# Will this change to a Trainium2 kernel pass its check?

The kernel runs 3 model parts in a row (pythia, gemma, granited) on the 8 cores of one Trainium2 chip. It is written with Tile and Bass and kept as a source tree under src/, which a build step joins into one file. The check builds it, runs it in the instruction-level simulator with the race detector on, and compares the outputs with a reference. The source before the change passes.

## The change

~~~diff
--- a/src/common/exchange.py
+++ b/src/common/exchange.py
@@ -94,13 +94,12 @@
             mask = [e for e in range(16) if TO_ROOT[rank // 4] >> e & 1]
             return [(0, 1 << e, slot(rank)[n * i : n * i + n], src[n * i : n * i + n]) for i, e in enumerate(mask)]
         self.direct(sends, dst, n)
-    def all_gather(self, dst, src, rows, packets):
-        self.direct(
-            lambda rank, chip: [
-                (to, 1 << engine, dst(rank, half), src(half))
-                for to in range(N_CORES)
-                for half, engine in enumerate(BY_XOR[chip[to].pnc ^ chip[rank].pnc])
-            ],
-            rows, packets,
-        )
+    def all_gather(self, halves, landing, packets):
+        def sends(rank, chip):
+            pairs = [(to, BY_XOR[chip[to].pnc ^ chip[rank].pnc]) for to in range(N_CORES)]
+            return [(to, 1 << e, *half) for to, two in pairs for e, half in zip(two, halves(rank))]
+        self.direct(sends, landing, packets)
+def row_halves(place, src):
+    n = src.shape[0] // 2
+    return lambda rank: [(place(rank, rows), src[rows]) for rows in (slice(0, n), slice(n, 2 * n))]
 
--- a/src/common/norms.py
+++ b/src/common/norms.py
@@ -11,8 +11,6 @@
 def rstd_sqrt(k, out, root, mean, eps):
     k.nc.scalar.activation(root, mean, ACTF.Sqrt, bias=k.consts.column(eps)[:])
     k.nc.vector.reciprocal(out, root)
-def sum_shares(nc, out, shares, eps, junk):
-    nc.vector.tensor_scalar(out=junk, in0=shares, scalar1=1.0, scalar2=eps, op0=ALU.mult, op1=ALU.add, accum_out=out)
 def gain(nc, engine, out, values, scale, bias=None):
     if engine == "s":
         if bias is None:
--- a/src/common/plan.py
+++ b/src/common/plan.py
@@ -22,10 +22,8 @@
         **stack(0, hid3=18432, hid0=18432, hid2=18432, hid1=18432),
         **stack(116736, h2=18432, w1=24576, w2=24576),
         **stack(190240, x1T=4096, mlp=8288, tok=928, first=2176, xs=2304, x1=2656),
-        **stack(116736, y2=13920, x_next=4096),
         **stack(135168, down1=8064),
-        **stack(151424, last=4768),
-        **stack(159744, x1_all=24576),
+        **stack(159744, out=24576),
     },
     "granited": {
         **stack(0, gu01=16384, xm=2048, q0=12288, act=6144, gu00=16384, small=2048, o0=8192, q1=8192, gain=2048),
@@ -46,9 +44,9 @@
     "pythia: y, gemma: w_qkv first xT wo wr w0 qkv mixT q low att xs",
     "gemma: wo wr w0 h2 mixT low x1T mlp tok first xs x1 w2",
     "gemma: hid3 hid0 hid2 hid1 wo wr w0 h2 w1 w2 low x1T mlp tok first xs x1, shared: shared",
-    "gemma: hid1 hid2 hid3 wo wr w0 y2 x_next down1 last x1_all tok first xs x1, granited: q0 k0 const",
-    "gemma: hid2 hid3 wo wr w0 y2 x_next down1 last x1_all tok first xs x1, granited: q0 k0 o0 v0 const",
-    "gemma: hid3 wo wr w0 y2 down1 last x1_all tok first xs x1, granited: q0 k0 o0 v0 gu00 xt act small gain const",
+    "gemma: hid1 hid2 hid3 wo w0 down1 out tok first xs x1, granited: q0 k0 const",
+    "gemma: hid2 hid3 wo w0 down1 out tok first xs x1, granited: q0 k0 o0 v0 const",
+    "gemma: hid3 wo w0 down1 out tok first xs x1, granited: q0 k0 o0 v0 gu00 xt act small gain kv0 const",
     "granited: gu01 xm q0 act gu00 small o0 q1 gain gu10 gu11 d00 d01 d10 d11 recv2 k0 v1 k1 o1 kv1 rows const recv,"
     "shared: shared",
 )
@@ -61,7 +59,7 @@
     "gemma": {
         "xT": (0, 1, 6), "k": (2,), "v": (3,), "rot": (7,), "q": (4, 5), "scores": (6,), "probs": (1,), "mix": (7,),
         "gain": (7, 2), "warm": (4, 5, 5, 5), "row": (1,), "y": (2, 3), "mean_y": (0,), "mean_x": (6,), "x1T": (0, 7),
-        "r2": (6,), "unit": (4, 5, 2, 3), "unit_relay": (2, 3, 4, 5, 0, 1), "down": (6, 7), "last": (7, 0),
+        "r2": (6,), "unit": (4, 5, 2, 3), "unit_relay": (2, 3, 4, 5, 0, 1), "down": (6, 7), "mean_z": (0,),
     },
     "granited": {"s": (6,), "kt": (5, 0), "mm": (1, 2, 3), "small": (4,)},
 }
--- a/src/gemma/config.py
+++ b/src/gemma/config.py
@@ -12,7 +12,6 @@
 ROOT_D = 1.0 / 48.0
 CAP = 50.0
 SCORE = 0.0625 / CAP
-WORDS = COLS // 2 + 1
 def input_shard_spec():
     return {
         "w_q": (None, ALL),
--- a/src/gemma/down.py
+++ b/src/gemma/down.py
@@ -1,85 +1,45 @@
-from src.common.base import BF16, F32, P
-from src.common.exchange import open_block
+from src.common.base import F32, P
+from src.common.exchange import open_block, row_halves
 from src.common.handover import store
 from src.common.matmul import accumulate
-from src.common.norms import rstd_pow, square_sum, sum_shares
 from src.common.vector import add_scaled, times
-from src.gemma.config import COLS, D, EPS, NG, NT, ROOT_D
+from src.gemma.config import COLS, D, NG, NT
 from src.gemma.consts import row_gain
+from src.gemma.oproj import my_share, scale, share
 from src.gemma.plan import allocate_down
 ORDER = [(r, g, j) for some in (range(6), (6, 7)) for g in range(NG) for r in some for j in range(3)]
-def product(k, t, use, cols):
-    y = k.bank(use, [P, cols.stop - cols.start])
-    accumulate(k.nc, y[:], [(k.hid[t, g][:, r, j, :], k.w_down[9 * r + 3 * g + j][:, cols]) for r, g, j in ORDER])
-    return y
-def evacuate(k, y, cols, out):
-    words = (cols.stop - cols.start) // 2
-    square_sum(k.nc, y[:], k.junk[:, 0 : 2 * words], ROOT_D, out[:, words : words + 1])
-    k.last_part = times(k.nc, out.bitcast(BF16)[:, 0 : 2 * words], y[:], k.g_m2[:, cols])
-def down_tile(k, t):
-    cols = slice(0, COLS)
-    evacuate(k, product(k, t, "down", cols), cols, k.y2_mine[t][:])
-def down_last(k, t):
-    for h in range(2):
-        cols = slice(h * COLS // 2, (h + 1) * COLS // 2)
-        part = k.y2_mine[t][:, h, :]
-        evacuate(k, product(k, t, "last", cols), cols, part)
-        k.ex_out.root(k.y2_last, part, lambda r: k.y2_last[:, r, h, :])
-def rms(k, dst, shares, scratch):
-    n = shares.shape[1]
-    sum_shares(k.nc, scratch[:, 0:1], shares, EPS, scratch[:, 1 : n + 1])
-    rstd_pow(k, dst, scratch[:, 0:1])
-def output_scale(k, t):
-    rms(k, k.tok[t]["r"][:, 4:5], k.y2[t][:, :, COLS // 2], k.tok[t]["sum2"])
+def product(k, t):
+    z = k.bank("down", [P, COLS])
+    accumulate(k.nc, z[:], [(k.hid[t, g][:, r, j, :], k.w_down[9 * r + 3 * g + j]) for r, g, j in ORDER])
+    my_share(k, t, "z", z[:])
+    k.last_part = times(k.nc, k.zg[t % 2][:], z[:], k.g_m2[:])
 def finish(k, t):
-    y2 = k.y2[t][:].bitcast(BF16)[:, :, 0:COLS]
-    add_scaled(k.nc, k.out_tile[t % 2][:], y2, k.tok[t]["r"][:, 4:5], k.x1_all[t][:])
+    add_scaled(k.nc, k.out_mine[t][:], k.zg[t % 2][:], scale(k, t, "z"), k.x1[:, t, :])
+    rows = k.out_rows[t]
+    if t:
+        k.ex_out.root(rows, k.out_mine[t][:], lambda rank: rows[:, rank, :])
+    else:
+        k.ex_out.all_gather(row_halves(lambda rank, part: rows[part, rank, :], k.out_mine[t]), rows, 32)
 def store_tile(k, t):
-    store(k, k.nc.sync, slice(P * t, P * t + P), slice(0, D), k.out_tile[t % 2][:].rearrange("p r c -> p (r c)"))
-def finish_last(k, t):
-    nc, half, rows, r = k.nc, COLS // 2, slice(P * t, P * t + P), k.tok[t]["r"][:, 4:5]
-    got = k.y2_last[:].rearrange("p r h c -> p (r h) c")
-    rms(k, r, got[:, :, half // 2], k.sum_last)
-    y2 = got.bitcast(BF16)[:, :, 0:half]
-    o, x1 = (tile[:].rearrange("p r (h c) -> p (r h) c", h=2) for tile in (k.out_tile[t % 2], k.x1_all[t]))
-    nc.scalar.mul(o[:, 10:16, :], y2[:, 10:16, :], r)
-    for a, b, queue in ((0, 6, nc.sync), (10, 16, nc.scalar), (6, 10, nc.sync)):
-        if a == 10:
-            nc.vector.tensor_add(o[:, a:b, :], o[:, a:b, :], x1[:, a:b, :])
-        else:
-            add_scaled(nc, o[:, a:b, :], y2[:, a:b, :], r, x1[:, a:b, :])
-        store(k, queue, rows, slice(half * a, half * b), o[:, a:b, :].rearrange("p r c -> p (r c)"))
-def gather_rows(k, dst, src):
-    rows = lambda half: slice(64 * half, 64 * half + 64)
-    k.ex_out.all_gather(lambda rank, half: dst[rows(half), rank, :], lambda half: src[rows(half)], dst, 32)
-def send_x1(k, t):
-    gather_rows(k, k.x1_all[t], k.x1[:, t, :])
+    store(k, k.nc.sync, slice(P * t, P * t + P), slice(0, D), k.out_rows[t][:].rearrange("p r c -> p (r c)"))
 def next_rows(k):
-    x = k.map.tile("x_next", "x_next", [32, 2048])
-    k.nc.vector.tensor_copy(x[:], k.out_tile[0][0:32].rearrange("p r c -> p (r c)")[:, 0:2048])
-    return x
+    return k.out_rows[0][0:32].rearrange("p r c -> p (r c)")[:, 0:2048]
 def down(k):
     allocate_down(k)
     k.map.free("xs")
     k.g_m2 = row_gain(k, k.map.tile("xs", "g_m2", [P, COLS], F32), 1)
-    k.nc.scalar.memzero(k.y2_last[:])
-    k.ex_out = open_block(k, "gemma_out", [*k.y2, *k.x1_all, k.y2_last], 9, 6)
-    send_x1(k, 0)
-    for t in range(NT - 1):
-        down_tile(k, t)
-        gather_rows(k, k.y2[t], k.y2_mine[t])
-        send_x1(k, t + 1)
+    k.ex_out = open_block(k, "gemma_out", [k.rows["z"], *k.out_rows], 2 * NT, 6)
+    for t in range(NT):
+        product(k, t)
+        share(k, t, "z")
         if t:
-            output_scale(k, t - 1)
             finish(k, t - 1)
-        if t == 0:
+        else:
             k.ex_hid.settle()
         yield
-    down_last(k, NT - 1)
-def finish_all(k):
-    output_scale(k, NT - 2)
-    finish(k, NT - 2)
-    store_tile(k, NT - 2)
-    finish_last(k, NT - 1)
+def finish_last(k):
+    finish(k, NT - 1)
+    for t in range(2, NT):
+        store_tile(k, t)
     k.ex_out.settle()
 
--- a/src/gemma/oproj.py
+++ b/src/gemma/oproj.py
@@ -3,32 +3,35 @@
 from src.common.norms import gain, rstd_pow, square_sum
 from src.common.vector import add_scaled, times
 from src.gemma.config import COLS, EPS, ROOT_D
-def my_share(k, t, i, values):
+MEANS = "yxz"
+def my_share(k, t, n, values):
+    i = MEANS.index(n)
     square_sum(k.nc, values, k.junk[:, 0 : values.shape[1]], ROOT_D, k.tok[t]["mine"][:, i : i + 1])
 def share(k, t, n):
-    nc, i = k.nc, "yx".index(n)
+    nc, i = k.nc, MEANS.index(n)
     ps = k.bank("row", [1, P])
     nc.tensor.matmul(ps[:], k.tok[t]["mine"][:, i : i + 1], k.consts.ident32[:], start=True, stop=True)
     row = k.row[n][32 * t : 32 * t + 1, :]
     k.last_row = nc.scalar.copy(row, ps[:])
-    k.ex_mix.everyone(k.rows[n][32 * t : 32 * t + 8, :], row, "R p q -> S (R p) q")
+    block = k.ex_out if n == "z" else k.ex_mix
+    block.everyone(k.rows[n][32 * t : 32 * t + 8, :], row, "R p q -> S (R p) q")
 def output_projection(k, t):
     y = k.bank("y", [P, COLS])
     yield from accumulating(k.nc, y[:], [(k.mixT[t][:, i // 2, i % 2, :], k.wo[:, i, :]) for i in range(16)], (7,))
-    my_share(k, t, 0, y[:])
+    my_share(k, t, "y", y[:])
     times(k.nc, k.yg[t][:], y[:], k.g_a2[:])
 def scale(k, t, n):
     nc, eight = k.nc, slice(32 * t, 32 * t + 8)
     ps = k.bank("mean_" + n, [P, 1])
     nc.tensor.matmul(ps[:], k.rows[n][eight, :], k.consts.ones32[eight, 0:1], start=True, stop=True)
-    r = k.tok[t]["r"][:, 2 * "yx".index(n) : 2 * "yx".index(n) + 2]
+    r = k.tok[t]["r"][:, 2 * MEANS.index(n) : 2 * MEANS.index(n) + 2]
     nc.vector.tensor_scalar_add(r[:, 0:1], ps[:], EPS)
     rstd_pow(k, r[:, 1:2], r[:, 0:1])
     return r[:, 1:2]
 def residual(k, t):
     r = scale(k, t, "y")
     add_scaled(k.nc, k.x1[:, t, :], k.yg[t][:], r, k.xs[:, t, :])
-    my_share(k, t, 1, k.x1[:, t, :])
+    my_share(k, t, "x", k.x1[:, t, :])
 def mlp_input(k, t):
     nc = k.nc
     main = k.x1[:, t, 0:256].rearrange("p (m j) -> p j m", j=2)
--- a/src/gemma/plan.py
+++ b/src/gemma/plan.py
@@ -1,7 +1,7 @@
 from src.common.arena import Map
 from src.common.base import F32, N_CORES, P
 from src.common.layer import Layer
-from src.gemma.config import COLS, D, HD, KD, NG, NT, T, WORDS
+from src.gemma.config import COLS, D, HD, KD, NG, NT, T
 def begin(program, ins, out):
     k = Layer(program, Map(program.arena, "gemma"), ins, out)
     m, k.w_down, k.hid = k.map, [], {}
@@ -60,7 +60,6 @@
     k.tok = [
         {
             "mine": m.tile("tok", f"mine{t}", [P, 8], F32),
-            "sum2": m.tile("tok", f"sum2_{t}", [P, 9], F32),
             "r": m.tile("tok", f"r{t}", [P, 8], F32),
         }
         for t in range(NT)
@@ -80,12 +79,8 @@
             k.hid[t, g] = k.map.tile(f"hid{t}", f"hid{t}{g}", [P, N_CORES, 3, P])
 def allocate_down(k):
     m = k.map
-    m.free("wr")
-    k.y2 = m.tiles("y2", "y2_", NT - 1, [P, N_CORES, WORDS], F32)
-    k.x1_all = m.tiles("x1_all", "x1_", NT, [P, N_CORES, COLS])
-    k.y2_mine = m.tiles("x1_all", "y2_mine", NT - 1, [P, WORDS], F32)
-    k.y2_mine.append(m.tile("x1_all", "y2_mine3", [P, 2, COLS // 4 + 1], F32))
-    k.out_tile = m.tiles("wr", "out", 2, [P, N_CORES, COLS])
-    k.y2_last = m.tile("last", "y2_last", [P, N_CORES, 2, COLS // 4 + 1], F32)
-    k.sum_last = m.tile("last", "sum_last", [P, 2 * N_CORES + 1], F32)
+    k.out_rows = m.tiles("out", "out_rows", NT, [P, N_CORES, COLS])
+    k.out_mine = m.tiles("out", "out_mine", NT, [P, COLS])
+    k.zg = m.tiles("out", "zg", 2, [P, COLS], F32)
+    k.row["z"], k.rows["z"] = m.tile("out", "row_z", [P, P], F32), m.tile("out", "rows_z", [P, P], F32)
 
--- a/src/granited/attention.py
+++ b/src/granited/attention.py
@@ -115,6 +115,6 @@
     v.tensor_copy(send[:].rearrange("p g0 (g1 b) -> p g0 g1 b", g1=2), mt[:].rearrange("p (b g1 g0) -> p g0 g1 b", g1=2, g0=2))
     k.loads.advance(gate)
     mg = k.recv["mg", l % 2]
-    k.ex.all_gather(lambda rank, half: mg[64 * half : 64 * half + 64, rank, :], lambda half: send[:, half, :], mg, 32)
+    k.ex.all_gather(lambda rank: [(mg[64 * g0 : 64 * g0 + 64, rank, :], send[:, g0, :]) for g0 in range(2)], mg, 32)
     return mg
 
--- a/src/granited/layers.py
+++ b/src/granited/layers.py
@@ -16,7 +16,7 @@
 def take_input(k, x):
     own_columns(k, k.nc.scalar, k.nc.scalar.copy, k.own[:], x, OWN)
     k.gains = transpose_rows(k, k.gain_rows[:], "const", "gains")
-    k.xt = transpose_rows(k, x[:], "xt", "xt_in")
+    k.xt = transpose_rows(k, x, "xt", "xt_in")
     k.gain_a = gain_tile(k, "g_a", 0)
 def first_layer(k, meanwhile):
     k.nc.scalar.preload_act_table(ACTF.Sqrt)
--- a/src/granited/mlp.py
+++ b/src/granited/mlp.py
@@ -1,4 +1,5 @@
 from src.common.base import ACTF, ALU, BF16, F32
+from src.common.exchange import row_halves
 from src.granited.attention import act
 from src.granited.config import BATCH, KCH, LAYERS
 from src.granited.loads import of
@@ -35,11 +36,9 @@
     send = k.map.turn("act", "h_send", [128, 128])
     v.tensor_copy(send[:], ht[:])
     hg = k.recv["hg", l % 2]
-    k.ex.all_gather(
-        lambda rank, half: hg[32 * (rank % 4) + 16 * half : 32 * (rank % 4) + 16 * half + 16, rank // 4, :],
-        lambda half: send[64 * half : 64 * half + 64, :],
-        hg, 32,
-    )
+    at = lambda rank, row: 32 * (rank % 4) + row // 4
+    place = lambda rank, rows: hg[at(rank, rows.start) : at(rank, rows.stop), rank // 4, :]
+    k.ex.all_gather(row_halves(place, send), hg, 32)
     return hg
 def down(k, l, hg):
     ps = k.bank("mm", [128, 2, BATCH])
--- a/src/granited/residual.py
+++ b/src/granited/residual.py
@@ -1,4 +1,5 @@
 from src.common.base import BF16, F32
+from src.common.exchange import row_halves
 from src.common.handover import store
 from src.common.matmul import accumulate, transposes
 from src.common.vector import add_scaled
@@ -21,11 +22,8 @@
     send = k.map.turn("act", "x_send", [128, 2 * BATCH])
     flat = lambda t: t[:].rearrange("p a b -> p (a b)")
     add_scaled(k.nc, send[:], flat(ps), 0.5, flat(xr))
-    k.ex.all_gather(
-        lambda rank, half: dst[16 * rank + 8 * half : 16 * rank + 8 * half + 8].rearrange("p c b -> p (c b)"),
-        lambda half: send[64 * half : 64 * half + 64, :],
-        dst, 32,
-    )
+    place = lambda rank, rows: dst[16 * rank + rows.start // 8 : 16 * rank + rows.stop // 8].rearrange("p c b -> p (c b)")
+    k.ex.all_gather(row_halves(place, send), dst, 32)
     new = k.map.turn("recv2", "xr", [128, 2, BATCH], F32)
     add_scaled(k.nc, new[:], ps[:], 0.5, xr[:])
     return new
@@ -39,10 +37,6 @@
     nc.vector.tensor_copy(fin[:], rows[:].rearrange("b p m -> b m p"))
     fin = fin[:].rearrange("b m p -> b (m p)")
     out = k.recv["out", 0]
-    k.ex.all_gather(
-        lambda rank, half: out[16 * half : 16 * half + 16, OWN * rank : OWN * rank + OWN],
-        lambda half: fin[16 * half : 16 * half + 16, :],
-        out, 16,
-    )
+    k.ex.all_gather(row_halves(lambda rank, rows: out[rows, OWN * rank : OWN * rank + OWN], fin), out, 16)
     store(k, nc.sync, slice(0, BATCH), slice(0, D), out[:])
 
--- a/src/schedule.py
+++ b/src/schedule.py
@@ -2,7 +2,7 @@
 from src.common.relay import Relay
 from src.gemma import loads as gemma_loads
 from src.gemma import plan as gemma_plan
-from src.gemma.down import down, finish_all, next_rows, store_tile
+from src.gemma.down import down, finish_last, next_rows, store_tile
 from src.gemma.gate_up import later_groups
 from src.gemma.heads import attention, first_pair, first_tile, k_and_v, open_kv, second_pair
 from src.gemma.middle import first_group, output_projections
@@ -60,15 +60,14 @@
     constants(k)
     run(tiles, 1)
     k.loads.advance(g.last_part)
-    x = next_rows(g)
     store_tile(g, 0)
     run(tiles, 1)
     k.loads.advance(g.last_part)
     store_tile(g, 1)
     run(tiles)
     k.loads.advance(g.last_part)
-    take_input(k, x)
-    first_layer(k, lambda: finish_all(g))
+    take_input(k, next_rows(g))
+    first_layer(k, lambda: finish_last(g))
     return k
 def schedule(program, ins, outs):
     p = pythia_stages(program, ins["pythia"], outs[0])
~~~

## Review

The diff rewrites all_gather in src/common/exchange.py and opens gemma_out with 2 * NT and 6 over new tiles. This look, taken from that hunk, asks what those two numbers mean and how everyone and settle order their sends.

~~~text
$ cat -n src/common/exchange.py | sed -n '1,80p'
1	import concourse.bass as bass
2	from src.common.base import GROUP, N_CORES
3	from src.common.routes import BY_XOR, TO_ROOT, arms, engines, route
4	RING = 59
5	class Exchange:
6	    def __init__(self, tc):
7	        self.tc, self.blocks = tc, []
8	def open_block(k, name, outs, arrivals, lanes, pile=False):
9	    blocks = k.exchange.blocks
10	    blocks.append(Block(k.exchange.tc, name, outs, arrivals, lanes, pile, first=not blocks))
11	    return blocks[-1]
12	class Block:
13	    def __init__(self, tc, name, outs, arrivals, lanes, pile, first):
14	        self.tc, self.pile = tc, pile
15	        n = RING if first else arrivals + lanes
16	        self.block = tc.collective(replica_groups=GROUP, shared_outs=[o[:] for o in outs], sems=n, stream=name)
17	        self.cc = self.block.__enter__()
18	        slots = list(self.cc.sems)[n - arrivals - lanes :]
19	        self.arrivals, self.lanes = slots[:arrivals], slots[arrivals:]
20	        self.unread = []
21	        self.expected = {}
22	    def arrival(self):
23	        sem = self.arrivals.pop(0)
24	        self.expected[id(sem)] = 0
25	        return sem
26	    def landed(self, sem, acquire):
27	        return self.cc.wait_inc(sem, self.expected.pop(id(sem)), acquire=[a[:] for a in acquire])
28	    def turn(self):
29	        self.lanes.append(self.lanes.pop(0))
30	    def _lane(self):
31	        lane = self.lanes[0]
32	        if not self.pile:
33	            self.turn()
34	            while any(u[0] is lane for u in self.unread):
35	                self.settle_oldest()
36	        return lane
37	    def settle_oldest(self):
38	        lane = self.unread[0][0]
39	        mine = [u for u in self.unread if u[0] is lane]
40	        self.unread = [u for u in self.unread if u[0] is not lane]
41	        count = sum(u[1] for u in mine)
42	        self.cc.wait_inc(lane, count, acquire_for_writing=[u[2] for u in mine], block_collective=True)
43	    def settle(self, keep=0):
44	        while len(self.unread) > keep:
45	            self.settle_oldest()
46	    def release(self, tile):
47	        while any(u[2].tensor.name == tile[:].tensor.name for u in self.unread):
48	            self.settle_oldest()
49	    def _sent(self, lane, count, src):
50	        if self.block is not None:
51	            self.block.__exit__(None, None, None)
52	            self.block = None
53	        self.unread.append((lane, count, src))
54	    def broadcast(self, dst, src, to=None, **pattern):
55	        arrived, lane = to or self.arrivals.pop(0), self._lane()
56	        inc = self.cc.remote_dma_broadcast_einops(dst, src, remote_sem=arrived, local_sem=lane, **pattern)
57	        self._sent(lane, self.tc.nc.gpsimd.remote_dma_broadcast_local_sem_inc, src)
58	        if to is None:
59	            self.cc.wait_inc(arrived, inc, acquire=[dst])
60	        else:
61	            self.expected[id(to)] += inc
62	    def everyone(self, dst, src, pattern):
63	        self.broadcast(dst, src, repeat=pattern)
64	    def direct(self, sends, landing, packets=None):
65	        arrived, lane = self.arrivals.pop(0), self._lane()
66	        due = []
67	        for rank, chip in arms(self.tc):
68	            if not due:
69	                all_sends = [(r, to, mask) for r in range(N_CORES) for to, mask, *_ in sends(r, chip)]
70	                due = [sum(engines(route(chip[r], chip[to], m)) for r, to, m in all_sends if to == me) for me in range(N_CORES)]
71	            transfers = []
72	            for to, mask, dst, src in sends(rank, chip):
73	                there = bass.Dst(dst, rid=chip[to].rid, pnc=chip[to].pnc, write_sem=arrived.sem)
74	                how = dict(dma_engine_mask=route(chip[rank], chip[to], mask))
75	                if packets is None:
76	                    transfers.append(bass.RemoteDMATransfer(srcs=[src], dsts=[there], **how))
77	                else:
78	                    form = bass.DmaForm("packet", rows=packets)
79	                    transfers.append(bass.RemoteDMATransfer(pieces=[([bass.Src(src)], [there])], forms=[form], **how))
80	            self.cc.remote_dma_fused(transfers, local_sem=lane)
~~~

Lines 13-20 and 54-59 show that the numbers count arrival semaphores and lanes, and lines 49-53 that the block's entry closes at its first send. The end of direct was not shown. This look, following the hunk further, asks what direct waits for and acquires, and how root addresses receivers.

~~~text
$ cat -n src/common/exchange.py | sed -n '80,108p'
80	            self.cc.remote_dma_fused(transfers, local_sem=lane)
81	            own = sum(engines(t.dma_engine_mask) for t in transfers)
82	            if len(set(due)) > 1 and due[rank]:
83	                self.cc.wait_inc(arrived, due[rank], acquire=[landing[:]])
84	        self._sent(lane, own, src)
85	        if len(set(due)) == 1:
86	            return self.cc.wait_inc(arrived, due[0], acquire=[landing[:]])
87	    def to_mate(self, dst, src, landing):
88	        self.direct(lambda rank, chip: [(rank ^ 1, None, dst(rank), src(rank))], landing)
89	    def pair(self, slots, src, landing):
90	        self.direct(lambda rank, chip: [(to, m, slots[rank & 1], src) for to, m in ((rank ^ 1, 0x00FF), (rank, 0xFF00))], landing)
91	    def root(self, dst, src, slot):
92	        n = src.shape[0] // 8
93	        def sends(rank, chip):
94	            mask = [e for e in range(16) if TO_ROOT[rank // 4] >> e & 1]
95	            return [(0, 1 << e, slot(rank)[n * i : n * i + n], src[n * i : n * i + n]) for i, e in enumerate(mask)]
96	        self.direct(sends, dst, n)
97	    def all_gather(self, dst, src, rows, packets):
98	        self.direct(
99	            lambda rank, chip: [
100	                (to, 1 << engine, dst(rank, half), src(half))
101	                for to in range(N_CORES)
102	                for half, engine in enumerate(BY_XOR[chip[to].pnc ^ chip[rank].pnc])
103	            ],
104	            rows, packets,
105	        )
~~~

Lines 80-86 show that direct records one source for all its sends, the last of its loop, and waits for a full landing. Root only waits on receivers that are due. This look, from the plan.py hunk that adds out and kv0 and drops wr, y2 and last, asks which bytes those regions hold and which lines list them together.

~~~text
$ cat -n src/common/plan.py | sed -n '1,72p'
1	SBUF_BYTES = 212480
2	ALIGN = 32
3	def stack(at, **sizes):
4	    out = {}
5	    for name, size in sizes.items():
6	        assert size % ALIGN == 0, (name, size)
7	        out[name] = (at, size)
8	        at += size
9	    assert at <= SBUF_BYTES, (out, at)
10	    return out
11	REGIONS = {
12	    "shared": stack(210688, shared=1792),
13	    "pythia": {
14	        **stack(0, wup=51200, hmT=20480, head=89600),
15	        **stack(161280, att=28960, hid=10240, mix=3072, early=4480, late=2656),
16	        **stack(0, sum=16384, y=20480),
17	        **stack(55296, part=16384, dn=66560, recv=20480, spare=2560, land=19456, res=9504),
18	    },
19	    "gemma": {
20	        **stack(36864, w_qkv=18432, xT=18432, wo=9216, wr=9216, w0=24576, qkv=18432, mixT=16384, q=8192),
21	        **stack(184320, low=5920, att=12384),
22	        **stack(0, hid3=18432, hid0=18432, hid2=18432, hid1=18432),
23	        **stack(116736, h2=18432, w1=24576, w2=24576),
24	        **stack(190240, x1T=4096, mlp=8288, tok=928, first=2176, xs=2304, x1=2656),
25	        **stack(116736, y2=13920, x_next=4096),
26	        **stack(135168, down1=8064),
27	        **stack(151424, last=4768),
28	        **stack(159744, x1_all=24576),
29	    },
30	    "granited": {
31	        **stack(0, gu01=16384, xm=2048, q0=12288, act=6144, gu00=16384, small=2048, o0=8192, q1=8192, gain=2048),
32	        **stack(73728, gu10=16384, gu11=16384, d00=8192, d01=8192, d10=8192, d11=8192, recv2=3968),
33	        **stack(143232, k0=8192, v1=8192),
34	        **stack(159744, k1=8192, o1=8192, kv1=4096, rows=4096, const=18304, recv=8064),
35	        **stack(63488, v0=8192),
36	        **stack(130656, kv0=4096),
37	        **stack(156192, xt=1024),
38	        **stack(184320, gain_rows=4096),
39	    },
40	}
41	LIVE = (
42	    "pythia: wup hmT head att hid mix early late",
43	    "pythia: wup hmT dn att hid mix early late",
44	    "pythia: sum y part dn recv spare land res hid mix late, gemma: w_qkv first",
45	    "pythia: sum y recv spare land res late, gemma: w_qkv first xT wo wr w0 qkv att xs",
46	    "pythia: y, gemma: w_qkv first xT wo wr w0 qkv mixT q low att xs",
47	    "gemma: wo wr w0 h2 mixT low x1T mlp tok first xs x1 w2",
48	    "gemma: hid3 hid0 hid2 hid1 wo wr w0 h2 w1 w2 low x1T mlp tok first xs x1, shared: shared",
49	    "gemma: hid1 hid2 hid3 wo wr w0 y2 x_next down1 last x1_all tok first xs x1, granited: q0 k0 const",
50	    "gemma: hid2 hid3 wo wr w0 y2 x_next down1 last x1_all tok first xs x1, granited: q0 k0 o0 v0 const",
51	    "gemma: hid3 wo wr w0 y2 down1 last x1_all tok first xs x1, granited: q0 k0 o0 v0 gu00 xt act small gain const",
52	    "granited: gu01 xm q0 act gu00 small o0 q1 gain gu10 gu11 d00 d01 d10 d11 recv2 k0 v1 k1 o1 kv1 rows const recv,"
53	    "shared: shared",
54	)
55	BANKS = {
56	    "pythia": {
57	        "warm": (3,), "ga": (6,), "rot": (2,), "norm": (4, 5, 6, 7), "norm3": (6, 7, 6), "qkv": (0, 1, 2, 3, 4, 5),
58	        "qkt": (0, 1, 5, 6), "scores": (2,), "probs": (3,), "values": (7,), "mix": (6,), "bup": (6,),
59	        "up": (4, 5, 0, 1), "down": (0, 1, 2, 3), "sums": (4, 5),
60	    },
61	    "gemma": {
62	        "xT": (0, 1, 6), "k": (2,), "v": (3,), "rot": (7,), "q": (4, 5), "scores": (6,), "probs": (1,), "mix": (7,),
63	        "gain": (7, 2), "warm": (4, 5, 5, 5), "row": (1,), "y": (2, 3), "mean_y": (0,), "mean_x": (6,), "x1T": (0, 7),
64	        "r2": (6,), "unit": (4, 5, 2, 3), "unit_relay": (2, 3, 4, 5, 0, 1), "down": (6, 7), "last": (7, 0),
65	    },
66	    "granited": {"s": (6,), "kt": (5, 0), "mm": (1, 2, 3), "small": (4,)},
67	}
68	def check():
69	    for line in LIVE:
70	        used = []
71	        for part in line.split(","):
72	            layer, names = part.strip().split(":")
~~~

The diff puts out at 159744 to 184320, where lines 20-39 of the old source hold x1_all, over k1, o1, kv1 and rows of granited; kv0 lies at 130656, in the former x_next. Whether those tiles live together was not shown. This look, from the removed free call, asks where maps free, turn and claim regions and where granited loads are gated.

~~~text
$ grep -rnE '\.free\(|def (free|turn|tiles?|close|release|advance|window|region|of|bank|store)\b|map\.(tile|tiles|turn)\(|loads\.|recv\[|release_all' src
src/pythia/sums.py:42:    b16 = k.map.tile("res", "b16", [P, 2, NCH * OW])
src/pythia/sums.py:46:    bsum = k.map.tile("spare", "bsum", [P, NCH * OW], F32)
src/pythia/sums.py:48:    x16, xres = k.map.tile("res", "x16", [P, total]), k.map.tile("res", "xres", [P, total], F32)
src/pythia/sums.py:60:    k.xlast = k.map.tile("late", "xlast", [P, CW])
src/pythia/down.py:34:    k.part = k.map.tiles("part", "part", 16, [P, CW]) + k.map.tiles("sum", "part_", len(work) - 16, [P, CW])
src/pythia/norm.py:20:    junk = k.map.turn("att", "junk", [P, SPLIT], n=1)
src/pythia/norm.py:33:    k.xn[i] = k.map.turn("head", "xn", [P, D])
src/pythia/consts.py:7:    k.mask = k.map.tile("early", "mask", [P, T])
src/pythia/consts.py:22:    k.ga = k.map.tile("early", "g32a", [P, KD, 2], F32)
src/pythia/consts.py:25:    nc, g16 = k.nc, k.map.tile("late", "g16m", [P, 2, KD])
src/pythia/consts.py:28:    k.gm = k.map.tile("early", "g32m", [P, 2, KD], F32)
src/pythia/consts.py:38:    k.trig = k.map.tile("early", "trig", [P, ROT, 2, NT], F32)
src/pythia/consts.py:43:    k.cos2 = k.map.tile("early", "cos2", [P, NT, 2 * ROT], F32)
src/pythia/consts.py:44:    k.sin2 = k.map.tile("early", "sin2", [P, NT, 2 * ROT], F32)
src/pythia/consts.py:54:    k.bup = k.map.tile("late", "bup", [P, NF], F32)
src/pythia/plan.py:29:    k.w_down = k.map.tiles("dn", "w_down", NF, [P, D])
src/pythia/plan.py:30:    k.w_o = k.map.tiles("dn", "w_o", 3, [P, D])
src/pythia/plan.py:32:    return k.map.turn("late", name, shape, F32, n=4)
src/pythia/attention.py:12:    sm, nmax = k.map.turn("att", "sm", [P, T], F32), small(k, "nmax", [P, 1])
src/pythia/attention.py:14:    k.pe[i, h] = k.map.turn("att", "pe", [P, T])
src/pythia/attention.py:19:    k.pt[i, h] = k.map.turn("att", "pt", [P, NT, P])
src/pythia/qkv.py:19:        k.rot[i] = k.map.turn("att", "rot", [P, 2 * HC, 2 * ROT], F32)
src/pythia/qkv.py:20:        k.qk[i] = k.map.turn("att", "qk", [P, 2 * HC, HD])
src/pythia/qkv.py:31:    scratch = [k.map.turn("att", name, shape, F32)[:] for name in ("rot_t1", "rot_t2")]
src/schedule.py:22:    k.loads = pythia_loads.batches(k)
src/schedule.py:23:    k.loads.advance()
src/schedule.py:26:    k.loads.advance()
src/schedule.py:34:    k.loads = gemma_loads.batches(k)
src/schedule.py:35:    k.loads.advance()
src/schedule.py:39:    k.loads.advance()
src/schedule.py:54:    k.loads, k.keys_relay = granited_loads.batches(k), Relay(k, "keys", ("pe", "dve", "act"))
src/schedule.py:59:    k.loads.advance(g.last_part)
src/schedule.py:62:    k.loads.advance(g.last_part)
src/schedule.py:66:    k.loads.advance(g.last_part)
src/schedule.py:69:    k.loads.advance(g.last_part)
src/gemma/down.py:58:    x = k.map.tile("x_next", "x_next", [32, 2048])
src/gemma/down.py:63:    k.map.free("xs")
src/gemma/down.py:64:    k.g_m2 = row_gain(k, k.map.tile("xs", "g_m2", [P, COLS], F32), 1)
src/gemma/consts.py:17:    k.gm = one_plus(k, k.map.tile("x1", "gm", [P, 2], F32), k.gm_raw[:])
src/gemma/consts.py:18:    k.gr = one_plus(k, k.map.tile("x1", "gr", [16, 2], F32), k.gr_raw[:])
(100 lines in all)
~~~

The list was cut at 40 of 100 lines, so not all frees and loads were shown; src/schedule.py lines 54-69 gate granited loads on g.last_part. This look, following begin's Map from src/common/arena.py in the diff, asks how tiles lying over another region are freed and ordered.

~~~text
$ cat -n src/common/arena.py | sed -n '1,80p'
1	from src.common.base import BF16, BYTES, F32
2	from src.common.plan import ALIGN, BANKS, REGIONS, check
3	BANK_BYTES = 2048
4	def tile_bytes(shape, dtype):
5	    size = BYTES[dtype]
6	    for n in shape[1:]:
7	        size *= n
8	    return (size + ALIGN - 1) // ALIGN * ALIGN
9	def by_slice(steps, tiles):
10	    return [(tile, i) for (a, b), tile in zip(steps, tiles) for i in range(b - a)]
11	class Arena:
12	    def __init__(self, sbuf, psum):
13	        check()
14	        self.sbuf, self.psum, self.made = sbuf, psum, 0
15	    def bank(self, n, shape, dtype=F32, name="ps"):
16	        self.made += 1
17	        return self.psum.tile(list(shape), dtype, name=f"{name}_{self.made}", offset=n * BANK_BYTES)
18	class Map:
19	    def __init__(self, arena, layer):
20	        self.arena, self.regions, self.banks = arena, REGIONS[layer], BANKS.get(layer, {})
21	        self.used, self.turns = dict.fromkeys(self.regions, 0), {}
22	        self.calls = dict.fromkeys(self.banks, 0)
23	    def _reserve(self, region, name, size):
24	        start, room = self.regions[region]
25	        at = self.used[region]
26	        assert at + size <= room, (region, name, at, size, room)
27	        self.used[region] = at + size
28	        return start + at
29	    def tile(self, region, name, shape, dtype=BF16):
30	        at = self._reserve(region, name, tile_bytes(shape, dtype))
31	        return self.arena.sbuf.tile(list(shape), dtype, name=name, offset=at)
32	    def tiles(self, region, name, n, shape, dtype=BF16):
33	        return [self.tile(region, f"{name}{i}", shape, dtype) for i in range(n)]
34	    def turn(self, region, name, shape, dtype=BF16, n=2):
35	        size = tile_bytes(shape, dtype)
36	        if (region, name) not in self.turns:
37	            self.turns[region, name] = [self._reserve(region, name, n * size), size, 0]
38	        at, room, count = ring = self.turns[region, name]
39	        assert size <= room, (region, name, size, room)
40	        ring[2] += 1
41	        return self.arena.sbuf.tile(list(shape), dtype, name=name, offset=at + count % n * room)
42	    def free(self, *regions):
43	        for region in regions:
44	            self.used[region] = 0
45	            for key in [k for k in self.turns if k[0] == region]:
46	                del self.turns[key]
47	    def bank(self, use, shape, dtype=F32):
48	        banks = self.banks[use]
49	        n = banks[self.calls[use] % len(banks)]
50	        self.calls[use] += 1
51	        return self.arena.bank(n, shape, dtype, use)
~~~

Lines 29-46 of arena.py place each tile at an explicit offset, and free resets bookkeeping; they add no ordering themselves. This look, from the schedule.py hunk, asks in which order down stages, store_tile, take_input, first_layer and the load batches are emitted.

~~~text
$ cat -n src/schedule.py | sed -n '28,100p'
28	    up_rest(k)
29	    return k
30	def pythia_to_gemma(program, p, ins, out):
31	    parts = pythia_down(p)
32	    run(parts, 1)
33	    k = gemma_plan.begin(program, ins, out)
34	    k.loads = gemma_loads.batches(k)
35	    k.loads.advance()
36	    run(parts, 1)
37	    k.x = p.y
38	    gemma_plan.allocate_attention(k)
39	    k.loads.advance()
40	    open_kv(k)
41	    first_tile(k)
42	    run(parts, 1)
43	    first_pair(k)
44	    run(parts)
45	    k_and_v(k)
46	    second_pair(k)
47	    return k
48	def gemma_stages(k):
49	    last = attention(k)
50	    output_projections(k, last)
51	    first_group(k)
52	def gemma_to_granited(program, g, ins, out):
53	    k = granited_plan.begin(program, ins, out)
54	    k.loads, k.keys_relay = granited_loads.batches(k), Relay(k, "keys", ("pe", "dve", "act"))
55	    load_small(k)
56	    later_groups(g)
57	    tiles = down(g)
58	    run(tiles, 1)
59	    k.loads.advance(g.last_part)
60	    constants(k)
61	    run(tiles, 1)
62	    k.loads.advance(g.last_part)
63	    x = next_rows(g)
64	    store_tile(g, 0)
65	    run(tiles, 1)
66	    k.loads.advance(g.last_part)
67	    store_tile(g, 1)
68	    run(tiles)
69	    k.loads.advance(g.last_part)
70	    take_input(k, x)
71	    first_layer(k, lambda: finish_all(g))
72	    return k
73	def schedule(program, ins, outs):
74	    p = pythia_stages(program, ins["pythia"], outs[0])
75	    g = pythia_to_gemma(program, p, ins["gemma"], outs[1])
76	    gemma_stages(g)
77	    r = gemma_to_granited(program, g, ins["granited"], outs[2])
78	    for n in range(1, LAYERS):
79	        layer(r, n)
80	    r.ex.settle()
~~~

The order of schedule.py lines 52-69 gates granited loads on g.last_part, from the diff's context. This look, from granited_loads in the earlier list, asks which tiles each batch allocates.

~~~text
$ cat -n src/granited/loads.py | sed -n '1,80p'
1	from functools import partial
2	from src.common.stream import Batches, Load, whole
3	from src.granited.config import E, HID, KCH, LAYERS, OWN
4	from src.granited.plan import place
5	PLAN = (3, 2, 2, 2, 3, 2, 3, 3, 3, 2, 3, 3, 2)
6	def tile(k, name, layer, shape):
7	    out = k.streamed[name, layer] = k.map.turn(place(name, layer), name, [128] + shape, n=1)
8	    return out
9	def of(k, layer, *names):
10	    return [k.streamed[name, layer] for name in names]
11	def rows(k, name, l):
12	    return k.ins[name][l].rearrange("(p c) n -> p c n", c=KCH)
13	def wq(k, l):
14	    return [whole(tile(k, "wq", l, [KCH, 256]), rows(k, "w_q", l))]
15	def wkv(k, l):
16	    return [whole(tile(k, name, l, [KCH, E]), rows(k, "w_" + name[1], l)) for name in ("wk", "wv")]
17	def kc(k, l):
18	    src = k.ins["k_past"][l].rearrange("b o (q s) e -> (b o q) s e", q=4)
19	    out = tile(k, "kc", l, [64 * E])
20	    return [Load([out], [(out[:].rearrange("p (s e) -> p s e", e=E), src)])]
21	def vc(k, l):
22	    src = k.ins["v_past"][l].rearrange("(b1 b2) o (p c) e -> (b2 o p) b1 (c e)", b2=2, c=4)
23	    return [whole(tile(k, "vc", l, [16, 4 * E]), src)]
24	def wo(k, l):
25	    return [whole(tile(k, "wo", l, [KCH, OWN]), k.ins["w_o"][l].rearrange("(c p) n -> p c n", p=128))]
26	def wgu(k, l, quarter):
27	    out, chunks = tile(k, f"wgu{quarter}", l, [2, 4, HID]), slice(4 * quarter, 4 * quarter + 4)
28	    return [Load([out], [(out[:, i], rows(k, name, l)[:, chunks, :]) for i, name in enumerate(("w_gate", "w_up"))])]
29	def wd(k, l, a):
30	    src = k.ins["w_down"][l].rearrange("(a p c) n -> a p c n", a=2, c=KCH)
31	    return [whole(tile(k, f"wd{a}", l, [KCH, OWN]), src[a])]
32	def batches(k):
33	    units = [partial(kc, k, 0)]
34	    for l in range(LAYERS):
35	        units += [partial(load, k, l) for load in (wq, wkv, vc, wo)]
36	        units += [partial(wgu, k, l, quarter) for quarter in range(4)]
37	        units += [partial(wd, k, l, a) for a in range(2)]
38	        units += [partial(kc, k, l + 1)] * (l + 1 < LAYERS)
39	    return Batches(k.stream, "granited", units, PLAN)
~~~

Lines 5 and 32-39 of loads.py give batches of three, two, two and two units over the four advances of schedule.py, starting with kc, wq and wkv. Where each lies was not shown. This look, from the place import in loads.py line 4, asks which region every granited tile and the receive block take.

~~~text
$ cat -n src/granited/plan.py | sed -n '1,80p'
1	from src.common.arena import Map
2	from src.common.base import F32
3	from src.common.layer import Layer
4	from src.granited.config import BATCH, D, KCH, KT_PITCH, LAYERS, OWN
5	def place(name, layer):
6	    n = layer % 2
7	    fixed = {"wk": "q0", "wv": "q0", "vc": "v1" if layer else "v0"}
8	    two = {"wq": "q%d", "kc": "k%d", "wo": "o%d", "wd0": "d%d0", "wd1": "d%d1"}
9	    two.update({"wgu0": "gu%d0", "wgu1": "gu%d0", "wgu2": "gu%d1", "wgu3": "gu%d1"})
10	    return fixed[name] if name in fixed else two[name] % n
11	def begin(program, ins, out):
12	    k = Layer(program, Map(program.arena, "granited"), ins, out)
13	    m, c, k.streamed = k.map, {}, {}
14	    k.gain_rows = m.tile("gain_rows", "gain_rows", [2 * LAYERS, D])
15	    for name, shape in (
16	        ("kt", [BATCH, KT_PITCH]), ("angles", [2, 32]), ("mask", [BATCH]), ("ones", [128]), ("rot_q0", [128]), ("rot_q1", [128]), ("rot_k", [128]),
17	        ("qx", [BATCH * 32 + 32]), ("ptx", [4, 16 * 32 + 32]), ("keep", [2, 64]),
18	        ("swap", [2, 2, 32]), ("full", [128]), ("rep_m", [4, BATCH]),
19	    ):
20	        c[name] = m.tile("const", name, [128] + shape)
21	    c["wide"], c["one"] = m.tile("const", "wide", [1, 2, 4, 32]), m.tile("const", "one", [1, 1])
22	    c["cs"] = m.tile("const", "cos_sin", [128, 2], F32)
23	    k.own = m.tile("const", "x_own", [BATCH, OWN])
24	    k.const = c
25	    shapes = (("mg", "recv", [8, 2 * BATCH]), ("xm", "xm", [KCH, BATCH]), ("hg", "recv", [2, KCH * BATCH]), ("xa", "recv2", [KCH, BATCH]))
26	    k.recv = {(name, l): m.tile(region, f"{name}_{l}", [128] + shape) for name, region, shape in shapes for l in range(2)}
27	    k.recv["out", 0] = m.tile("rows", "out_rows", [BATCH, D])
28	    return k
~~~

Lines 5-10 of granited/plan.py show the first batch takes k0 and q0, and lines 14-27 create recv, xm, recv2 and rows tiles at once over gemma bytes. This look, from the layers.py hunk, asks where the granited block opens.

~~~text
$ cat -n src/granited/layers.py | sed -n '1,60p'
1	from src.common.base import ACTF
2	from src.common.exchange import open_block
3	from src.common.handover import own_columns
4	from src.granited.attention import attention
5	from src.granited.config import LAYERS, OWN
6	from src.granited.consts import (
7	    build_early, build_late, build_patterns, build_rotations, gain_tile, transpose_rows, zero_backgrounds,
8	)
9	from src.granited.keys import BLOCKS, join_kv, key_blocks
10	from src.granited.mlp import down, mlp
11	from src.granited.residual import add_and_gather, finish, project_out, transpose_own
12	def constants(k):
13	    build_early(k)
14	    build_patterns(k)
15	    zero_backgrounds(k)
16	def take_input(k, x):
17	    own_columns(k, k.nc.scalar, k.nc.scalar.copy, k.own[:], x, OWN)
18	    k.gains = transpose_rows(k, k.gain_rows[:], "const", "gains")
19	    k.xt = transpose_rows(k, x[:], "xt", "xt_in")
20	    k.gain_a = gain_tile(k, "g_a", 0)
21	def first_layer(k, meanwhile):
22	    k.nc.scalar.preload_act_table(ACTF.Sqrt)
23	    def beside_norm():
24	        key_blocks(k, 0, BLOCKS)
25	        wkv = join_kv(k, 0)
26	        build_rotations(k)
27	        return wkv
28	    def beside_scores():
29	        meanwhile()
30	        k.ex = open_block(k, "granited", list(k.recv.values()), 4 * LAYERS, 2)
31	    mg = attention(k, 0, k.xt, k.gain_a, None, beside_norm, beside_scores)
32	    k.xr = transpose_own(k)
33	    build_late(k)
34	    rest(k, 0, mg)
35	def layer(k, l):
36	    gain = gain_tile(k, "g_a", l)
37	    wkv = join_kv(k, l)
38	    rest(k, l, attention(k, l, k.xt, gain, wkv))
39	def rest(k, l, mg):
40	    gain = gain_tile(k, "g_m", l)
41	    ps = project_out(k, l, mg)
42	    k.xr = add_and_gather(k, ps, k.xr, k.recv["xm", l % 2])
43	    hg = mlp(k, l, k.recv["xm", l % 2], gain)
44	    if l + 1 < LAYERS:
45	        key_blocks(k, l + 1, BLOCKS[:2])
46	    ps = down(k, l, hg)
47	    if l + 1 < LAYERS:
48	        k.xt = k.recv["xa", l % 2]
49	        k.xr = add_and_gather(k, ps, k.xr, k.xt)
50	        key_blocks(k, l + 1, BLOCKS[2:])
51	    else:
52	        finish(k, ps, k.xr)
~~~

Line 30 of layers.py opens the granited block after meanwhile, so that opening, with the recv and rows tiles among its outs, is emitted after finish_last. The new finish needs bank 0 (mean_z), which granited kt also holds. This look, following beside_scores, asks what attention keeps open around that point and where the load gate stands.

~~~text
$ cat -n src/granited/attention.py | sed -n '42,120p'
42	    xg, parts = scaled_input(k, xt, gain, g, BATCH)
43	    wkv = beside_norm() or wkv
44	    (wq,) = of(k, l, "wq")
45	    ps, ms = qkv_matmuls(k, xg, wq, wkv, lambda: mean_square(k, parts, c["ones"][:]))
46	    r = rstd(k, ms)
47	    qkv = act(k, "qkv", [128, 3, BATCH])
48	    s.copy(qkv[:], ps[:])
49	    s.preload_act_table(ACTF.Exp)
50	    rot, rot_k = rotate(k, qkv)
51	    if l == 0:
52	        k.loads.advance(k.last_rotated)
53	    v.tensor_mul(
54	        c["qx"][:, 0 : 32 * BATCH].rearrange("p (b f) -> p b f", f=32)[:, :, 0:GRP],
55	        rot[:].rearrange("p g b -> p b g"), r[:].unsqueeze(2).to_broadcast([128, BATCH, GRP]),
56	    )
57	    v.tensor_mul(c["kt"][:, :, 128:129], rot_k[:].unsqueeze(2), r[:].unsqueeze(2))
58	    return qkv, r
59	def new_values(k, qkv, r):
60	    vrep = act(k, "vrep", [128, BATCH, GRP])
61	    spread = lambda t: t.unsqueeze(2).to_broadcast([64, BATCH, GRP])
62	    k.nc.gpsimd.tensor_mul(vrep[64:128], spread(qkv[64:128, 2, :]), spread(r[64:128, :]))
63	    vx = k.bank("small", [128, E], BF16)
64	    k.nc.tensor.transpose(vx[:], vrep[64:128].rearrange("p b g -> p (b g)"), k.consts.ident[64:128, 64:128])
65	    return vx
66	def spread_probs(k, p):
67	    v, s, t, ident, ptx = k.nc.vector, k.nc.scalar, k.nc.tensor, k.consts.ident, k.const["ptx"]
68	    blocks = ptx[:, :, 0 : 16 * 32].rearrange("p a (b f) -> p a b f", f=32)
69	    for cc in range(2):
70	        pt = k.bank("mm", [128, 2, 128], BF16)
71	        for h in range(2):
72	            for b2 in range(2):
73	                t.transpose(pt[64 * b2 : 64 * b2 + 64, h, :], p[:, cc, 64 * h : 64 * h + 64], ident[:])
74	        src = pt[:].rearrange("p h (b x g) -> p h b x g", x=2, g=GRP)
75	        even = v.tensor_copy(blocks[0:64, 2 * cc : 2 * cc + 2, :, 0:4], src[0:64, :, :, 0])
76	        odd = s.copy(blocks[64:128, 2 * cc : 2 * cc + 2, :, 4:8], src[64:128, :, :, 1])
77	        apart(k.tc, odd, even, "one PSUM bank, but different quadrants")
78	def value_matmuls(k, vc):
79	    ptx, mix = k.const["ptx"], k.bank("mm", [128, E])
80	    for cc in range(2):
81	        for h in range(2):
82	            for i in range(4):
83	                for j in range(4):
84	                    b1, c4 = 4 * j + i, 2 * h + cc
85	                    lo = 32 * b1 - 8 * i
86	                    k.nc.tensor.matmul(
87	                        mix[32 * j : 32 * j + 32, :], ptx[:, 2 * cc + h, lo : lo + 32], vc[:, b1, E * c4 : E * c4 + E],
88	                        start=cc == 0 and h == 0 and i == 0, stop=cc == 1 and h == 1 and i == 3, skip_group_check=True,
89	                    )
90	    return mix
91	def attention(k, l, xt, gain, wkv, beside_norm=lambda: None, beside_scores=lambda: None):
92	    v, s, t = k.nc.vector, k.nc.scalar, k.nc.tensor
93	    qkv, r = projections(k, l, xt, gain, wkv, beside_norm)
94	    s_ps = scores(k)
95	    beside_scores()
96	    vx = new_values(k, qkv, r)
97	    bias, sums, pn, tot, rinv, pr = (small(k, name, 1) for name in ("bias", "sums", "pn", "tot", "rinv", "pr"))
98	    row_shift(k.nc, bias[:], s_ps[:, :, 0:129])
99	    p = act(k, "p", [128, 2, 128])
100	    exp_rows(k.nc, p[:], s_ps[:, :, 0:128], bias[:], total=sums[:])
101	    exp_rows(k.nc, pn[:], s_ps[:, 0, 128:129], bias[:])
102	    spread_probs(k, p)
103	    v.tensor_add(tot[:], sums[:], pn[:])
104	    v.reciprocal(rinv[:], tot[:])
105	    v.tensor_mul(pr[:], pn[:], rinv[:])
106	    vxp = act(k, "vxp", [128, E], F32)
107	    v.tensor_scalar(out=vxp[:], in0=vx[:], scalar1=pr[:], scalar2=None, op0=ALU.mult)
108	    s.preload_act_table(ACTF.Sqrt)
109	    mix = value_matmuls(k, *of(k, l, "vc"))
110	    mixn = act(k, "mixn", [128, E])
111	    add_scaled(k.nc, mixn[:], mix[:], rinv[:], vxp[:])
112	    mt = k.bank("mm", [64, 128], BF16)
113	    gate = t.transpose(mt[:], mixn[:], k.consts.ident[:])
114	    send = k.map.turn("act", "mix_send", [64, 2, 2 * BATCH])
115	    v.tensor_copy(send[:].rearrange("p g0 (g1 b) -> p g0 g1 b", g1=2), mt[:].rearrange("p (b g1 g0) -> p g0 g1 b", g1=2, g0=2))
116	    k.loads.advance(gate)
117	    mg = k.recv["mg", l % 2]
118	    k.ex.all_gather(lambda rank, half: mg[64 * half : 64 * half + 64, rank, :], lambda half: send[:, half, :], mg, 32)
119	    return mg
~~~

Line 95 runs meanwhile with s_ps open; line 52 advances the fifth batch earlier, with kc1 in k1, 159744 to 167936. That covers out_rows0 and part of out_rows1, as each holds 4608 bytes. This look, from loads.py's import, asks whether Batches orders a load after the earlier readers.

~~~text
$ cat -n src/common/stream.py | sed -n '1,80p'
1	from typing import Any, NamedTuple
2	from src.common.order import after as order_after
3	SEMS = 24
4	class Load(NamedTuple):
5	    tiles: Any
6	    parts: Any
7	def whole(tile, source):
8	    return Load([tile], [(tile[:], source)])
9	def in_steps(tile, source, step):
10	    n = tile.shape[1]
11	    return Load([tile], [(tile[:, i : i + step], source[:, i : i + step]) for i in range(0, n, step)])
12	class Stream:
13	    def __init__(self, tc):
14	        self.tc, self.nc = tc, tc.nc
15	        self.sems = [tc.alloc_semaphore(f"load{i}") for i in range(SEMS)]
16	        self.at = 0
17	    def section(self, name, loads, after=None):
18	        done, issued, count = {}, [], [0] * SEMS
19	        for load in loads:
20	            for part in load.parts:
21	                n = self.at
22	                self.at = (n + 1) % SEMS
23	                count[n] += 16
24	                issued.append((self.sems[n], count[n], part))
25	                done.setdefault(issued[-1][:2], []).extend(tile[:] for tile in load.tiles)
26	        with self.tc.tile_critical(name=name, done=done) as section:
27	            if after is not None:
28	                order_after(self.tc, section, after, "a section of the stream", sync=True)
29	            for i, (sem, value, (dst, src)) in enumerate(issued):
30	                if i >= SEMS:
31	                    self.nc.sync.wait_ge(*issued[i - SEMS][:2])
32	                self.nc.sync.dma_start(out=dst, in_=src).then_inc(sem, 16)
33	    def beside(self, queue, dst, src):
34	        queue.dma_start(out=dst, in_=src)
35	class Batches:
36	    def __init__(self, stream, name, units, plan):
37	        self.stream, self.name, self.units = stream, name, list(units)
38	        self.plan, self.made = list(plan), 0
39	    def advance(self, after=None):
40	        n = self.plan.pop(0) if self.plan else 0
41	        loads = [load for unit in self.units[:n] for load in unit()]
42	        del self.units[:n]
43	        self.made += 1
44	        if loads:
45	            self.stream.section(f"{self.name}{self.made}", loads, after)
~~~

Lines 26-32 of stream.py put the loads in a tile_critical section on sync, after its gate. Open are out_rows on cores root never writes, and bank 0. This look, from store in the diff and kt in plan.py, asks who runs the store and who opens kt.

~~~text
$ grep -rnE 'def store|def own_columns|k\.out\b|"kt"|def arms|in arms|[^_]If\(|rank ==|not rank|if rank|if me\b|dma_start|def key_blocks|on_root|root_only|tc\.core|memzero' src
src/gemma/down.py:37:def store_tile(k, t):
src/gemma/down.py:65:    k.nc.scalar.memzero(k.y2_last[:])
src/common/handover.py:3:def store(k, queue, rows, cols, tile):
src/common/handover.py:4:    queue.dma_start(out=k.out[rows, cols], in_=tile, cond=k.rank(queue) == 0)
src/common/handover.py:5:def own_columns(k, engine, copy, dst, rows, width):
src/common/stream.py:32:                self.nc.sync.dma_start(out=dst, in_=src).then_inc(sem, 16)
src/common/stream.py:34:        queue.dma_start(out=dst, in_=src)
src/common/routes.py:5:def arms(tc):
src/common/plan.py:66:    "granited": {"s": (6,), "kt": (5, 0), "mm": (1, 2, 3), "small": (4,)},
src/common/exchange.py:67:        for rank, chip in arms(self.tc):
src/granited/consts.py:19:        k.nc.scalar.memzero(k.const[name][:])
src/granited/plan.py:16:        ("kt", [BATCH, KT_PITCH]), ("angles", [2, 32]), ("mask", [BATCH]), ("ones", [128]), ("rot_q0", [128]), ("rot_q1", [128]), ("rot_k", [128]),
src/granited/attention.py:28:    qx, kt, ps = k.const["qx"], k.const["kt"], k.bank("s", [128, 2, 512])
src/granited/attention.py:57:    v.tensor_mul(c["kt"][:, :, 128:129], rot_k[:].unsqueeze(2), r[:].unsqueeze(2))
src/granited/keys.py:7:def key_blocks(k, layer, blocks):
src/granited/keys.py:8:    nc, kt, ident = k.nc, k.const["kt"], k.consts.ident
src/granited/keys.py:10:    banks = [k.bank("kt", [128, 8, 128], BF16) for _ in range(min(2, len(blocks)))]
~~~

The last lines showed that store is conditional on rank 0 (handover.py line 4), so unwritten out_rows elsewhere are not stored. Lines 7-10 of keys.py open kt inside key_blocks, and s starts at bank 6; the end of key_blocks was not shown. Left open are the tile claims in lib/, the body of own_columns and the semaphore ring. Does the changed kernel pass the check?

## Verdict

1. The change sends mean shares of z, finishes own columns, then gathers out_rows. down.py makes four everyone and four finish sends; the block has 8 arrivals and 6 lanes. exchange.py lines 31-36 settle a lane before reuse.
2. Memory: out (159744 to 184320) replaces x1_all over w2. kv0 (130656 to 134752) ends before down1 at 135168. out_rows holds 4 x 4608 bytes, to 178176.
3. The risk that weighs most: attention.py line 52 loads kc1 into k1 (159744 to 167936), over out_rows0 and part of out_rows1, before finish_last. loads.py line 5 and lines 33-38 put kc1 in the fifth batch. Stores 0 and 1 and take_input precede it in schedule.py; stream.py lines 26-32 put it on sync in a tile_critical section, which likely claims the tiles after their readers.
4. The granited rows and recv tiles lie over zg, rows_z, tok and x1. layers.py lines 29-30 open their block after finish_last, which ends with settle.
5. Only rank 0 waits for root landings (exchange.py lines 82-83); handover.py line 4 stores on rank 0, and out_rows0, which take_input reads, goes to every core.
6. mean_z takes bank 0 while s, from bank 6, is open. kt in bank 0 belongs to key_blocks, called earlier; its evacuation there is likely, not read.
7. row_halves gives the former slices in mlp.py and residual.py. Open: own_columns' body, ring reuse.

Forecast: passes.

## The check

~~~text
tile_stack_pythia_gemma_granited.py: 50 modules, 2450 lines
Relative error of output 0 in the simulator: 3.905e-03
Relative error of output 1 in the simulator: 6.765e-03
Relative error of output 2 in the simulator: 7.908e-03
1 passed
~~~

## What the pass rests on

The run passed with three outputs within tolerance, which does not show why. The likely load-bearing order is stores 0 and 1 before the kc1 section over their bytes. This look, from the tile_critical claim left open in the verdict, asks how the library handles a tile still to be read when a new one takes its slot.

~~~text
$ grep -rnE 'tile slot|last_use|last use|release.*(overlap|slot|tile)|overlap.*(tile|slot|releas)' lib/concourse
(library or docs, not printed)
~~~

The grep pointed to lib/concourse/tile_autobufs.py: around line 3614 for tiles placed on a live one, and line 3791 for the dependency of an allocation on an overlapping earlier release, where the two are not on mutually exclusive paths. This look, from those lines, asks when the first of the two applies.

~~~text
$ cat -n lib/concourse/tile_autobufs.py | sed -n '3560,3630p'
(library or docs, not printed)
~~~

Lines 3592-3619 of tile_autobufs.py are an assertion of autobufs on a schedule already committed; whether it bears on tiles placed by offset= was not shown. This look, from the sync queue in stream.py, asks whether the scheduler keeps program order on an engine or may move a store ahead.

~~~text
$ grep -rnE 'program order|in-order|waiting for tile slot|reorder' docs
(library or docs, not printed)
~~~

The docs lines, on engine queues and data reordering among other things, did not show whether the scheduler may move a store ahead. The kc1 section is emitted at attention.py line 52, before finish_last. This patch moves the store of tile 1 alone from schedule.py into finish_last: does the build then refuse the kernel over the bytes of out_rows1?

Store 1 is emitted before take_input, so out_rows1 (164352 to 168960) has its last reader before the fifth batch puts kc1 in k1 (159744 to 167936). With the store moved into finish_last, the kc1 section on sync should need a release of out_rows1 that comes after store 1, while store 1 stands behind that section on the same sync queue. Each would wait for the other, so the build should likely stop with a deadlock over tile slots.

~~~diff
--- a/src/gemma/down.py
+++ b/src/gemma/down.py
@@ -39,7 +39,7 @@
         yield
 def finish_last(k):
     finish(k, NT - 1)
-    for t in range(2, NT):
+    for t in range(1, NT):
         store_tile(k, t)
     k.ex_out.settle()
 
--- a/src/schedule.py
+++ b/src/schedule.py
@@ -63,7 +63,6 @@
     store_tile(g, 0)
     run(tiles, 1)
     k.loads.advance(g.last_part)
-    store_tile(g, 1)
     run(tiles)
     k.loads.advance(g.last_part)
     take_input(k, next_rows(g))
~~~

Deadlock at the build: Tile's scheduler likely reports a tile slot wait, with the kc1 section of the fifth granited batch waiting for out_rows1 and its store standing behind that section on sync.

~~~text
tile_stack_pythia_gemma_granited.py: 50 modules, 2449 lines
E   concourse.bass_interp.DeadlockException: Deadlock detected!
E   Tile kc_10593 (needed by I-14361, InstRemoteWaitInc from src/common/stream.py:26) is waiting for a slot of tag 'offset=159744 bytes=8192 bufs=1 align_bytes=32' of pool 'sbuf' (bufs=1); live tiles on the bytes of that tag's free slots: out_rows1_9547.
E   If tiles on the same bytes must be live at the same time, give one of them other bytes, for example with offset= or a larger ring window.
Core 0 deadlocked waiting for tile slot kc_10593 (space=SB, bytes=1048576, tag=Some("offset=159744 bytes=8192 bufs=1 align_bytes=32_sbuf_95")) in I-14361
(cores stuck: [0]; every core's waits and its program are in check.log)
1 failed
~~~

## Why

In the changed kernel, src/schedule.py emits store_tile(g, 1), which reads out_rows1, before first_layer. Inside that layer, src/granited/attention.py line 52 advances the batch that loads kc1 into k1, 159744 to 167936, which overlaps out_rows1 from 164352. That kernel passed. With store 1 moved into finish_last, after that load, Tile's scheduler deadlocked at the build: tile kc waited for a slot at offset 159744 while out_rows1 was live. Both the store and the load are issued on sync; the message does not show whether that shared queue matters. The runs do not isolate bank 0 or the semaphore ring.

Before the change the readers of x1_all 0 and 1, and in the version that passed those of out_rows 0 and 1, were emitted before the kc1 load onto their bytes; with one such reader emitted after it, the build deadlocked.

Read before the verdict: src/common/exchange.py:1-80, src/common/exchange.py:80-108, src/common/plan.py:1-72, src/common/arena.py:1-80, src/schedule.py:28-100, src/granited/loads.py:1-80, src/granited/plan.py:1-80, src/granited/layers.py:1-60, src/granited/attention.py:42-120, src/common/stream.py:1-80.
